# Will this change to a Trainium2 kernel pass its check?

The kernel runs 3 model parts in a row (falcon, hunyuan, whisper) on the 8 cores of one Trainium2 chip. It is written with Tile and Bass and kept as a source tree under src/, which a build step joins into one file. The check builds it, runs it in the instruction-level simulator with the race detector on, and compares the outputs with a reference. The source before the change passes.

## The change

~~~diff
--- a/src/common/arena.py
+++ b/src/common/arena.py
@@ -1,6 +1,6 @@
 import math
 import random
-from dataclasses import dataclass
+from dataclasses import dataclass, replace
 import concourse.bass as bass
 ALIGN = 32
 BANK = 2048
@@ -18,10 +18,12 @@
     at: int
     banks: int = 1
     bufs: int = 1
-def pack(bufs, stages, limit=SBUF_BYTES, tries=3000):
+def single(bufs):
+    return [replace(b, name=f"{b.name}#{i}", bufs=1) for b in bufs for i in range(b.bufs)]
+def pack(bufs, stages, limit=SBUF_BYTES, tries=1500):
     order = {s: i for i, s in enumerate(stages)}
     spans = {b.name: (order[b.first], order[b.last]) for b in bufs}
-    sizes = {b.name: -(-b.size // ALIGN) * ALIGN * b.bufs for b in bufs}
+    sizes = {b.name: -(-b.size // ALIGN) * ALIGN for b in bufs}
     dice = random.Random(0)
     weight = {b: sizes[b] * (100 if spans[b] == (0, len(stages) - 1) else 1) for b in sizes}
     best = None
@@ -50,20 +52,22 @@
         self.bufs = {b.name: b for b in bufs}
         self.banks = {b.name: b for b in banks}
         assert len(self.bufs) == len(bufs) and len(self.banks) == len(banks), "arena: a name is used twice"
-        self.where = pack(bufs, stages)
+        self.where = pack(single(bufs), stages)
+        self.turn = dict.fromkeys(self.bufs, 0)
         self.sbuf = stack.enter_context(tc.tile_pool(name="arena", bufs=1))
         self.psum = stack.enter_context(tc.tile_pool(name="banks", bufs=1, space=bass.MemoryType.PSUM))
     def tile(self, name, shape, dtype):
         b = self.bufs[name]
-        size = -(-b.size // ALIGN) * ALIGN
-        return _view(self.sbuf, name, shape, dtype, size, b.bufs, self.where[name])
+        slot = f"{name}#{self.turn[name] % b.bufs}"
+        self.turn[name] += 1
+        return _view(self.sbuf, slot, shape, dtype, -(-b.size // ALIGN) * ALIGN, 1, self.where[slot])
     def bank(self, name, shape, dtype):
         b = self.banks[name]
         return _view(self.psum, name, shape, dtype, b.banks * BANK, b.bufs, b.at * BANK)
 def _view(pool, name, shape, dtype, size, bufs, offset):
     count = math.prod(shape[1:])
     assert count * dtype_size(dtype) <= size, f"arena: {name} {shape} does not fit {size} bytes"
-    label = name.replace(".", "_")
+    label = name.replace(".", "_").replace("#", "_")
     flat = pool.tile([128, size // dtype_size(dtype)], dtype, name=label, tag=label, bufs=bufs, offset=offset)
     names = "abcd"[: len(shape) - 1]
     spread = f"p ({' '.join(names)}) -> p {' '.join(names)}"
--- a/src/common/stream.py
+++ b/src/common/stream.py
@@ -46,7 +46,8 @@
     def issue(self, count):
         for _ in range(count):
             load = self.next_load()
-            assert load, "stream: no load or no slot"
+            if not load:
+                return
             for where, src in load.parts:
                 self.fill(where(load.view), src)
     def fill(self, part, src):
--- a/src/falcon/plan.py
+++ b/src/falcon/plan.py
@@ -23,7 +23,7 @@
     Buf("f.mix", C.TT * 128 * 2, "f.attn0", "f.attn1", bufs=2),
     Buf("f.mixT", 2048, "f.attn0", "f.out"),
     *(Buf(f"f.mixG{n}", 2048, "f.norm", "f.out") for n in range(2)),
-    Buf("f.xo", 4096, "f.attn0", "f.out"),
+    Buf("f.xo", 4096, "f.qkv", "f.out"),
     *(Buf(f"f.x2{c}", 2048, "f.out", "f.end" if c < 2 else "h.norm") for c in range(4)),
     Buf("f.xn2", 4096, "f.norm2", "f.norm2"),
     Buf("f.h2T", 2 * 4096, "f.out", "f.up"),
--- a/src/hunyuan/config.py
+++ b/src/hunyuan/config.py
@@ -7,7 +7,7 @@
 HD = 88
 COLS = MINE * HD
 FF = 6144
-FF_CORE = FF // 2
+FF_CORE = FF // 8
 FT = FF_CORE // 128
 MEM, MD = 256, 1024
 MK = MD // 128
@@ -22,8 +22,8 @@
 SHARDS = {
     **{f"hunyuan_w_{n}": (None, ALL) for n in ("mod", "q", "k", "v", "ck", "cv")},
     **{f"hunyuan_b_{n}": (ALL,) for n in ("mod", "q", "k", "v", "ck", "cv")},
-    "hunyuan_w_up": (None, "hbm"),
-    "hunyuan_b_up": ("hbm",),
-    "hunyuan_w_down": ("hbm", None),
+    "hunyuan_w_up": (None, ALL),
+    "hunyuan_b_up": (ALL,),
+    "hunyuan_w_down": (ALL, None),
 }
 
--- a/src/hunyuan/mlp.py
+++ b/src/hunyuan/mlp.py
@@ -1,68 +1,65 @@
-from src.common.exchange import swap_with_pair
-from src.common.pipeline import contract, expand
+from src.common.exchange import all_gather, all_to_all
+from src.common.matmul import accumulate
+from src.common.transpose import leave
 from src.common.types import ACT, ALU, BF, F32
 from src.hunyuan import config as C
-def plan_loads(env):
-    up, down, plan = env.ins["hunyuan_w_up"], env.ins["hunyuan_w_down"], env.stream.plan
-    env.kept["h.w_up"] = [plan([128, C.KT, 256], up[:, 256 * m : 256 * m + 256].rearrange("(k p) c -> p k c", p=128)) for m in range(C.FT // 2)]
-    env.kept["h.w_down"] = [
-        [plan([128, 8, c.stop - c.start], down[1024 * m : 1024 * m + 1024, c].rearrange("(k p) c -> p k c", p=128)) for m in range(C.FT // 8)]
-        for c in C.CHUNKS
-    ]
-def up(env, first, last):
+GROUPS = ((1, 5), (5, 8))
+def load(env):
+    up, down = env.ins["hunyuan_w_up"], env.ins["hunyuan_w_down"]
+    w = env.kept["h.w_up"] = env.tile("h.wup", [128, C.KT, C.FF_CORE], BF)
+    env.stream.fill(w[:], up.rearrange("(k p) c -> p k c", p=128))
+    w = env.kept["h.w_down"] = env.tile("h.wdown", [128, C.FT, C.D], BF)
+    env.stream.fill(w[:], down.rearrange("(m p) c -> p m c", p=128))
+def gather(env):
     kept = env.kept
-    h2T, cols = kept["h.h2T"], kept["h.cols"]
-    if first == 0:
-        kept["h.hid"] = env.tile("h.hid", [128, C.FT, 2, C.N], BF)
-    hid = kept["h.hid"]
-    banks = [env.bank("h.up", [128, 2, C.N], F32)[:] for _ in range(2)]
-    expand(
-        env, kept["h.w_up"], banks, range(first, last), 2,
-        lhsT=lambda load, t, k: load[:, k, 128 * (t % 2) : 128 * (t % 2) + 128],
-        rhs=[h2T[:, :, k, :] for k in range(C.KT)],
-        out=lambda t: hid[:, t, :, :],
-        func=ACT.Gelu_apprx_tanh,
-        bias=lambda t: cols["b_up"][:, t : t + 1],
-        refills=lambda t: t % 2,
-    )
-def down(env, i, first, last):
+    h2G = kept["h.h2G"] = env.tile("h.h2G", [128, 8, C.KT, C.N], BF)
+    all_gather(env, h2G[:].rearrange("p r k t -> p r (k t)"), kept["h.h2T"][:].rearrange("p k t -> p (k t)"), "R p f -> S p R f")
+def hidden(env, t, out, rhs, bank):
+    kept = env.kept
+    n = out.shape[1:]
+    ps = env.bank(bank, [128, *n], F32)
+    accumulate(env, ps[:], [(kept["h.w_up"][:, k, 128 * t : 128 * t + 128], rhs(k)) for k in range(C.KT)])
+    env.nc.scalar.activation(out=out, in_=ps[:], func=ACT.Gelu_apprx_tanh, bias=kept["h.cols"]["b_up"][:, t : t + 1])
+def steps(env):
+    kept = env.kept
+    h2G = kept["h.h2G"]
+    hid = kept["h.hid"] = env.tile("h.hid", [128, C.FT, 8, C.N], BF)
+    for a, b in GROUPS:
+        for t in range(C.FT):
+            hidden(env, t, hid[:, t, a:b, :], lambda k: h2G[:, a:b, k, :], "h.up")
+            yield 0.55 * (b - a)
+    part = kept["h.part"] = env.tile("h.part", [C.N, 8, C.D], BF)
+    for b in range(8):
+        for i, c in enumerate(C.CHUNKS):
+            ps = env.bank("h.dn", [C.N, c.stop - c.start], F32)
+            units = (lambda m: kept["w.hid0"][:, m, :]) if b == 0 else (lambda m: hid[:, m, b, :])
+            accumulate(env, ps[:], [(units(m), kept["h.w_down"][:, m, c]) for m in range(C.FT)])
+            leave(env, part[:, b, c], ps[:], on_act=(b + i) % 2)
+            yield 1.6
+    parts = kept["h.parts"] = env.tile("h.parts", [C.N, 8, C.D], BF)
+    all_to_all(env, parts[:], part[:], "R p S f -> S p R f")
+class Filler:
+    def __init__(self, env):
+        self.steps, self.over = steps(env), 0.0
+    def __call__(self, us):
+        us -= self.over
+        while us > 0:
+            took = next(self.steps, None)
+            if took is None:
+                us = 0.0
+                break
+            us -= took
+        self.over = -us
+def finish(env):
     nc, kept = env.nc, env.kept
-    hid, gate, c = kept["h.hid"], kept["h.m5"], C.CHUNKS[i]
-    width = c.stop - c.start
-    if first == 0:
-        kept["h.dn"] = env.bank("h.dn", [C.N, 2, 512], F32)
-    ps = kept["h.dn"]
-    begin = [(ps[:, 1, 0:width], *env.rows.pair("h.down", C.N, c))] if first == 0 else []
-    def sums(load, t):
-        return [(ps[:, who, 0:width], hid[:, t, 1 - who, :], load[:, t % 8, :], who == 1) for who in range(2)]
-    def empty(s, step):
-        part = kept[f"h.part{i}"] = env.tile(f"h.part{i}", [C.N, width], BF)
-        ff = kept[f"h.ff{i}"] = env.tile(f"h.ff{i}", [C.N, width], F32)
-        s.wait(nc.vector, "pe", step)
-        s.step("dve", nc.vector.tensor_tensor(out=part[:], in0=ps[:, 0, 0:width], in1=gate[:, c], op=ALU.mult), part, ps, gate)
-        s.step("dve", nc.vector.tensor_tensor(out=ff[:], in0=ps[:, 1, 0:width], in1=gate[:, c], op=ALU.mult), ff, ps, gate)
-    contract(env, kept["h.w_down"][i], 8, range(first, last), C.FT - 1, begin, sums, lambda t: int(t % 8 == 7), empty if last == C.FT else None)
-def close(env, i):
-    nc, kept, c = env.nc, env.kept, C.CHUNKS[i]
-    width = c.stop - c.start
-    got = env.tile(f"h.got{i}", [C.N, width], BF)
-    swap_with_pair(env, got[:], kept[f"h.part{i}"][:])
-    ff = kept[f"h.ff{i}"]
-    nc.vector.tensor_tensor(out=ff[:], in0=ff[:], in1=kept["h.x2"][:, c], op=ALU.add)
-    y1 = env.tile(f"h.y1{i}", [C.N, width], BF)
-    nc.vector.tensor_tensor(out=y1[:], in0=ff[:], in1=got[:], op=ALU.add)
-    kept.setdefault("h.y1", []).append(y1)
-class Filler:
-    UP, DOWN = 1.1, 0.55
-    def __init__(self, env):
-        self.env, self.at, self.step = env, -1, 0
-    def __call__(self, us):
-        while us > 0.3 and self.at < len(C.CHUNKS):
-            cost = self.UP if self.at < 0 else self.DOWN
-            last = min(C.FT, self.step + max(1, round(us / cost)))
-            us -= cost * (last - self.step)
-            up(self.env, self.step, last) if self.at < 0 else down(self.env, self.at, self.step, last)
-            self.step = last
-            if last == C.FT:
-                self.at, self.step = self.at + 1, 0
+    x2, gate, parts = kept["h.x2"], kept["h.m5"], kept["h.parts"]
+    kept["h.y1"] = []
+    for i, c in enumerate(C.CHUNKS):
+        ps = env.bank("h.dn", [C.N, c.stop - c.start], F32)
+        accumulate(env, ps[:], [env.rows.pair("h.down", C.N, c)] + [(env.consts.ident[: C.N, : C.N], parts[:, r, c]) for r in range(8)])
+        ff = env.tile("h.ff", [C.N, c.stop - c.start], F32)
+        nc.vector.tensor_tensor(out=ff[:], in0=ps[:], in1=gate[:, c], op=ALU.mult)
+        y1 = env.tile(f"h.y1{i}", [C.N, c.stop - c.start], BF)
+        nc.vector.tensor_tensor(out=y1[:], in0=ff[:], in1=x2[:, c], op=ALU.add)
+        kept["h.y1"].append(y1)
 
--- a/src/hunyuan/out.py
+++ b/src/hunyuan/out.py
@@ -1,4 +1,3 @@
-from src.common.exchange import swap_with_pair
 from src.common.headnorm import head_rms
 from src.common.matmul import accumulate
 from src.common.norms import RowStats
@@ -76,20 +75,15 @@
     x2 = kept["h.x2"] = env.tile("h.x2", [C.N, C.D], F32)
     stats = kept["h.stats"] = RowStats(env, "h.ln", C.N, len(C.CHUNKS))
     ps = [env.bank(f"h.o{i}", [C.N, c.stop - c.start], F32) for i, c in enumerate(C.CHUNKS)]
-    groups = [(None, [env.rows.pair("h.co", C.N, c) for c in C.CHUNKS])]
-    groups += [(kept["h.w_co"][k // 2] if j == n - 1 else None, [(mixT[:, k + j, :], kept["h.w_co"][k // 2][:, j, c]) for c in C.CHUNKS]) for k, n in SLOTS for j in range(n)]
-    for i, (used_up, group) in enumerate(groups):
+    groups = [[env.rows.pair("h.co", C.N, c) for c in C.CHUNKS]]
+    groups += [[(mixT[:, k + j, :], kept["h.w_co"][k // 2][:, j, c]) for c in C.CHUNKS] for k, n in SLOTS for j in range(n)]
+    for i, group in enumerate(groups):
         for out, (lhsT, rhs) in zip(ps, group):
             nc.tensor.matmul(out[:], lhsT=lhsT, rhs=rhs, start=i == 0, stop=i == len(groups) - 1)
-        if used_up:
-            env.stream.release(used_up)
-            env.stream.issue(1)
     for i, (out, c) in enumerate(zip(ps, C.CHUNKS)):
         nc.vector.tensor_tensor(out=x2[:, c], in0=out[:], in1=kept["h.x1"][:, c], op=ALU.add)
         stats.add(i, x2[:, c])
 def norm2(env):
-    h2T = env.tile("h.h2T", [128, 2, C.KT, C.N], BF)
-    shifted(env, env.kept["h.x2"][:], env.kept["h.stats"].finish(C.EPS), 3, lambda k: h2T[:, 0, k, :])
-    swap_with_pair(env, h2T[:, 1, :, :], h2T[:, 0, :, :])
-    env.kept["h.h2T"] = h2T
+    h2T = env.kept["h.h2T"] = env.tile("h.h2T", [128, C.KT, C.N], BF)
+    shifted(env, env.kept["h.x2"][:], env.kept["h.stats"].finish(C.EPS), 3, lambda k: h2T[:, k, :])
 
--- a/src/hunyuan/plan.py
+++ b/src/hunyuan/plan.py
@@ -12,7 +12,7 @@
     Buf("h.modrows", 512, "f.up", "f.down"),
     Buf("h.modcols", 192, "f.up", "h.norm2"),
     Buf("h.m2", 4 * C.D, "h.attn", "h.out"),
-    Buf("h.m5", 4 * C.D, "h.attn", "w.out2"),
+    Buf("h.m5", 4 * C.D, "h.attn", "w.end"),
     Buf("h.mem", 4096, "f.out", "f.out"),
     Buf("h.memT", 4096, "f.out", "f.norm2"),
     Buf("h.ck", 1024, "f.norm2", "f.up"),
@@ -47,12 +47,15 @@
     Buf("h.cmix", 2 * C.D, "h.cross", "h.co"),
     Buf("h.cmixT", C.KT * C.N * 2, "h.co", "h.co"),
     Buf("h.x2", 4 * C.D, "h.co", "w.end"),
-    Buf("h.h2T", 2 * C.KT * C.N * 2, "h.out", "w.self"),
-    Buf("h.hid", C.FT * 2 * C.N * 2, "w.head", "w.out2"),
-    *(Buf(f"h.part{i}", 1024, "w.head", "w.end") for i in range(3)),
-    *(Buf(f"h.ff{i}", 2048, "w.head", "w.end") for i in range(3)),
-    *(Buf(f"h.got{i}", 1024, "h.norm2", "w.end") for i in range(3)),
-    *(Buf(f"h.y1{i}", 1024, "w.out2", "w.end") for i in range(3)),
+    Buf("h.h2T", C.KT * C.N * 2, "h.norm2", "w.self"),
+    Buf("h.wup", 2 * C.KT * C.FF_CORE, "h.co", "w.out"),
+    Buf("h.wdown", 2 * C.FT * C.D, "h.co", "w.out2"),
+    Buf("h.h2G", 16 * C.KT * C.N, "h.out", "w.out"),
+    Buf("h.hid", 16 * C.FT * C.N, "w.head", "w.out2"),
+    Buf("h.part", 16 * C.D, "w.out", "w.mlp"),
+    Buf("h.parts", 16 * C.D, "w.out", "w.mlp"),
+    Buf("h.ff", 2048, "w.mlp", "w.mlp", bufs=2),
+    *(Buf(f"h.y1{i}", 1024, "w.mlp", "w.end") for i in range(3)),
 ]
 BANKS = [
     Bank("h.vps", 0),
@@ -77,6 +80,6 @@
     Bank("h.cC", 2, banks=2, bufs=2),
     Bank("h.cpv", 0, bufs=2),
     Bank("h.up", 0, bufs=2),
-    Bank("h.dn", 0, banks=2),
+    Bank("h.dn", 0, bufs=2),
 ]
 
--- a/src/schedule.py
+++ b/src/schedule.py
@@ -33,7 +33,7 @@
 STAGES = [*f_plan.STAGES, *h_plan.STAGES, *w_plan.STAGES]
 def buffers():
     first, last = STAGES[0], STAGES[-1]
-    shared = [*consts.bufs(first, last), *biasrows.bufs(first, last), *stream.bufs(first, last, "f.qkv", "f.down")]
+    shared = [*consts.bufs(first, last), *biasrows.bufs(first, last), *stream.bufs(first, "h.co", "f.qkv", "f.down")]
     return [*shared, *f_plan.BUFS, *h_plan.BUFS, *w_plan.BUFS]
 def arena(tc, stack):
     return Arena(tc, stack, buffers(), [*f_plan.BANKS, *h_plan.BANKS, *w_plan.BANKS], STAGES)
@@ -43,7 +43,6 @@
     f_mlp.plan_loads(env)
     h_qkv.plan_loads(env)
     h_out.plan_loads(env)
-    h_mlp.plan_loads(env)
 def run(env):
     consts.build(env)
     env.stream = Stream(env)
@@ -137,17 +136,17 @@
         env.stream.issue(6)
         h_cross.run(env, filler)
         run_all(filler)
-        w_head.load(env)
+        h_mlp.load(env)
         h_out.cross_out(env)
         run_all(w_mem.piece(env, 5))
         w_attn.operands(env)
         h_out.norm2(env)
         w_head.take(env)
+        h_mlp.gather(env)
         w_attn.load_self(env)
         w_out.load(env)
         w_attn.load_cross(env)
-        fill = h_mlp.Filler(env)
-        fill(6)
+    fill = h_mlp.Filler(env)
     with pe_order(env, POOL_):
         w_layer.run(env, fill)
 
--- a/src/whisper/head.py
+++ b/src/whisper/head.py
@@ -1,21 +1,11 @@
-import concourse.bass as bass
 from src.common.exchange import all_gather, all_to_all, from_rank0
 from src.common.matmul import accumulate
 from src.common.norms import from_stats
-from src.common.types import ACT, ALU, BF, CORES, DVE_, F32
+from src.common.types import ALU, BF, CORES, DVE_, F32
 from src.hunyuan import config as H
+from src.hunyuan import mlp
 from src.whisper import config as C
 from src.whisper.out import WITH_STATS
-UNITS = 768
-UT = UNITS // 128
-def load(env):
-    quarter = env.nc.sync.partition_id() // 2
-    up = env.ins["hunyuan_w_up"].rearrange("(k p) c -> p k c", p=128)
-    down = env.ins["hunyuan_w_down"].rearrange("(m p) c -> p m c", p=128)
-    hu = env.kept["w.hu"] = env.tile("w.hu", [128, H.KT, UNITS], BF)
-    env.stream.fill(hu[:], up[:, :, bass.ds(quarter * UNITS, UNITS)])
-    hd = env.kept["w.hd"] = env.tile("w.hd", [128, UT, C.D], BF)
-    env.stream.fill(hd[:], down[:, bass.ds(quarter * UT, UT), 0 : C.D])
 def begin(env):
     nc = env.nc
     flag = env.kept["w.flag"] = env.tile("w.flag", [C.N, 1], F32)
@@ -26,25 +16,20 @@
 def take(env):
     kept = env.kept
     h0T = kept["w.h0T"] = env.tile("w.h0T", [128, H.KT, C.N], BF)
-    from_rank0(env, h0T[:], kept["h.h2T"][:, 0, :, :])
-    bias = kept["w.hbias"] = env.tile("w.hbias", [128, UT], F32)
-    quarter = env.nc.vector.partition_id() // 2
-    env.nc.vector.tensor_copy(out=bias[:], in_=kept["h.cols"]["b_up"][:, bass.ds(quarter * UT, UT)])
+    from_rank0(env, h0T[:], kept["h.h2T"][:])
     x2 = kept["w.x2"] = env.tile("w.x2", [C.N, C.D], F32)
     env.nc.gpsimd.tensor_scalar(out=x2[:], in0=kept["h.x2"][:, 0 : C.D], scalar1=kept["w.flag"][:, 0:1], scalar2=None, op0=ALU.mult)
 def hidden(env):
     kept = env.kept
-    hid = kept["w.hid0"] = env.tile("w.hid0", [128, UT, C.N], BF)
-    for t in range(UT):
-        ps = env.bank("w.hup", [128, C.N], F32)
-        accumulate(env, ps[:], [(kept["w.hu"][:, k, 128 * t : 128 * t + 128], kept["w.h0T"][:, k, :]) for k in range(H.KT)])
-        env.nc.scalar.activation(out=hid[:, t, :], in_=ps[:], func=ACT.Gelu_apprx_tanh, bias=kept["w.hbias"][:, t : t + 1])
+    hid = kept["w.hid0"] = env.tile("w.hid0", [128, H.FT, C.N], BF)
+    for t in range(H.FT):
+        mlp.hidden(env, t, hid[:, t, :], lambda k: kept["w.h0T"][:, k, :], "w.hup")
 def outputs(env):
     nc, kept = env.nc, env.kept
     ps = env.bank("w.hdn", [C.N, C.D], F32)
     for c in C.CHUNKS:
         pairs = [env.rows.pair("h.down", C.N, c, scale=kept["w.eighth"])]
-        pairs += [(kept["w.hid0"][:, m, :], kept["w.hd"][:, m, c]) for m in range(UT)]
+        pairs += [(kept["w.hid0"][:, m, :], kept["h.w_down"][:, m, c]) for m in range(H.FT)]
         accumulate(env, ps[:, c], pairs)
     part = env.tile("w.hpart", [C.N, 8, C.PART], BF)
     for i, engine in ((0, nc.gpsimd), (1, nc.vector)):
--- a/src/whisper/layer.py
+++ b/src/whisper/layer.py
@@ -4,32 +4,29 @@
 from src.whisper import attn, head, mlp, out
 def run(env, fill):
     head.hidden(env)
-    fill(1)
     head.outputs(env)
     fill(8)
     own, x, stats = head.share(env)
     mlp.load(env)
-    fill(11)
+    fill(7)
     hT = out.norm(env, x, "a", stats())
     fill(1)
     mixG = attn.self_attention(env, hT, fill)
-    fill(7)
+    fill(6)
     own, x, stats = out.project(env, mixG, 0, own, fill)
-    fill(7)
+    fill(6)
     hT = out.norm(env, x, "c", stats())
-    other.close(env, 0)
     mixG = attn.cross_attention(env, hT, fill)
     fill(6)
     own, x, stats = out.project(env, mixG, 1, own, fill)
     fill(100)
-    for i in range(3):
-        if i:
-            other.close(env, i)
     hT = out.norm(env, x, "m", stats())
     hid = mlp.hidden(env, hT)
+    other.finish(env)
+    part = mlp.outputs(env, hid)
     for i in range(3):
         finish.send(env, i)
-    with behind_loads(env, hid):
+    with behind_loads(env, part):
         finish.store(env)
-    mlp.outputs(env, hid, own)
+    mlp.share(env, part, own)
 
--- a/src/whisper/mlp.py
+++ b/src/whisper/mlp.py
@@ -21,7 +21,7 @@
     hidT = env.tile("w.hidT", [128, C.FT, C.N], BF)
     blocks(env, hidT, hid, C.FT)
     return hidT
-def outputs(env, hidT, own):
+def outputs(env, hidT):
     nc, kept = env.nc, env.kept
     ps = env.bank("w.dn", [C.N, C.D], F32)
     for c in C.CHUNKS:
@@ -34,6 +34,9 @@
     nc.vector.tensor_copy(out=part[:, 4:8, :], in_=ps[:, C.D // 2 :].rearrange("p (s c) -> p s c", s=4))
     parts = env.tile("w.parts", [C.N, 8, C.PART], BF)
     all_to_all(env, parts[:], part[:], "R p S f -> S p R f")
+    return parts
+def share(env, parts, own):
+    nc = env.nc
     ps = env.bank("w.sum", [C.N, C.PART], F32)
     accumulate(env, ps[:], [(env.consts.ident[: C.N, : C.N], parts[:, r, :]) for r in range(8)])
     y2 = env.tile("w.y2", [C.N, C.PART], BF)
--- a/src/whisper/plan.py
+++ b/src/whisper/plan.py
@@ -13,8 +13,6 @@
     *(Buf(f"w.yG{i}", 32 * (C.PART + 6), first, last) for i, (first, last) in enumerate((("w.self", "w.cross"), ("w.cross", "w.mlp")))),
     Buf("w.own", 4 * (C.PART + 6), "w.head", "w.out"),
     *(Buf(f"w.own{i}", 4 * (C.PART + 6), "w.out", "w.end") for i in range(2)),
-    Buf("w.hu", 2 * 11 * 768, "h.co", "w.head"),
-    Buf("w.hd", 2 * 6 * C.D, "h.co", "w.head"),
     Buf("w.wqk", 4 * C.KT * C.COLS, "h.norm2", "w.self"),
     Buf("w.wv", 2 * C.KT * C.COLS, "h.norm2", "w.self"),
     Buf("w.wout", 4 * C.KT * C.PART, "h.norm2", "w.out2"),
@@ -23,9 +21,8 @@
     Buf("w.wdown", 2 * C.FT * C.D, "w.self", "w.mlp"),
     Buf("w.flag", 32, "f.out", "w.head"),
     Buf("w.h0T", 2 * 11 * C.N, "h.out", "w.head"),
-    Buf("w.hbias", 32, "w.head", "w.head"),
     Buf("w.x2", 4 * C.D, "w.head", "w.head"),
-    Buf("w.hid0", 2 * 6 * C.N, "w.head", "w.head"),
+    Buf("w.hid0", 2 * 6 * C.N, "w.head", "w.out2"),
     Buf("w.gated", 2 * C.D, "w.head", "w.head", bufs=2),
     Buf("w.hpart", 2 * C.D, "w.head", "w.self"),
     Buf("w.hparts", 2 * C.D, "h.out", "w.self"),
~~~

## Review

This look asks how run defines fill, what surrounds the changed calls, and in which order the stages run.

~~~text
$ cat -n src/schedule.py | sed -n '80,159p'
80	    w_head.begin(env)
81	    with pe_order(env):
82	        f_out.first_half(env)
83	        env.stream.issue(4)
84	        h_mem.turn(env)
85	        f_out.run(env)
86	        mod = h_mod.run(env)
87	        next(mod)
88	        weave(f_out.norm(env), mod)
89	        run_all(mod)
90	        with behind_loads(env, env.kept["f.h2T"][:, 1, :, :]):
91	            env.stream.issue(4)
92	        h_mod.share(env)
93	        mem = h_mem.run(env)
94	        next(mem)
95	        env.stream.issue(1)
96	        f_mlp.up(env, 0, 4)
97	        run_all(mem)
98	        f_mlp.up(env, 4, 32)
99	        h_mod.fetch(env)
100	        f_mlp.down(env, 0)
101	        for i in (0, 1, 2):
102	            w_mem.fetch(env, i)
103	        h_qkv.operands(env)
104	        h_norm.begin(env)
105	        f_mlp.finish(env, 0)
106	        h_norm.add(env, 0)
107	        h_norm.add(env, 1)
108	        f_mlp.down(env, 1)
109	        f_mlp.down(env, 2, 0, 24, refill=False)
110	        h_mod.columns(env)
111	        f_mlp.finish(env, 1)
112	        h_norm.add(env, 2)
113	        h_norm.run(env)
114	        f_mlp.down(env, 2, 24, 32, refill=False)
115	        f_mlp.finish(env, 2)
116	        for i in (0, 1):
117	            run_all(w_mem.piece(env, i))
118	            w_mem.fetch(env, i + 3)
119	        with behind_sends(env, env.kept["h.hG"]):
120	            f_finish.run(env)
121	        with behind_loads(env, env.kept["h.hG"]):
122	            env.stream.issue(4)
123	        h_qkv.run(env)
124	        env.stream.issue(2)
125	        with behind_loads(env, env.kept["h.q"][0]):
126	            f_finish.store(env)
127	        h_mod.gates(env)
128	        h_cross.operands(env)
129	        h_attn.run(env)
130	        run_all(w_mem.piece(env, 2))
131	        w_mem.fetch(env, 5)
132	        h_out.run(env)
133	        run_all(w_mem.piece(env, 3))
134	        filler = w_mem.piece(env, 4, on_act=False)
135	        h_out.turn(env)
136	        h_out.cross_q(env)
137	        env.stream.issue(6)
138	        h_cross.run(env, filler)
139	        run_all(filler)
140	        w_head.load(env)
141	        h_out.cross_out(env)
142	        run_all(w_mem.piece(env, 5))
143	        w_attn.operands(env)
144	        h_out.norm2(env)
145	        w_head.take(env)
146	        w_attn.load_self(env)
147	        w_out.load(env)
148	        w_attn.load_cross(env)
149	        fill = h_mlp.Filler(env)
150	        fill(6)
151	    with pe_order(env, POOL_):
152	        w_layer.run(env, fill)
~~~

Line 149 defined fill inside the first pe_order block; the diff moves that definition ahead of the block at line 151 and drops fill(6), so the name remains defined. This look asks how the arena places buffers and how a name with several slots is handled.

~~~text
$ cat -n src/common/arena.py | sed -n '1,75p'
1	import math
2	import random
3	from dataclasses import dataclass
4	import concourse.bass as bass
5	ALIGN = 32
6	BANK = 2048
7	SBUF_BYTES = 212_800
8	@dataclass(frozen=True)
9	class Buf:
10	    name: str
11	    size: int
12	    first: str
13	    last: str
14	    bufs: int = 1
15	@dataclass(frozen=True)
16	class Bank:
17	    name: str
18	    at: int
19	    banks: int = 1
20	    bufs: int = 1
21	def pack(bufs, stages, limit=SBUF_BYTES, tries=3000):
22	    order = {s: i for i, s in enumerate(stages)}
23	    spans = {b.name: (order[b.first], order[b.last]) for b in bufs}
24	    sizes = {b.name: -(-b.size // ALIGN) * ALIGN * b.bufs for b in bufs}
25	    dice = random.Random(0)
26	    weight = {b: sizes[b] * (100 if spans[b] == (0, len(stages) - 1) else 1) for b in sizes}
27	    best = None
28	    for _ in range(tries):
29	        tried = {b: w * (1 + (best is not None) * (dice.random() - 0.5)) for b, w in weight.items()}
30	        where = _place(sorted(sizes, key=lambda b: (-tried[b], b)), sizes, spans)
31	        peak = max(where[b] + sizes[b] for b in where)
32	        if best is None or peak <= best[0]:
33	            best, weight = (peak, where), tried
34	        if peak <= limit:
35	            break
36	    assert best[0] <= limit, f"arena: needs {best[0]} bytes of {limit}"
37	    return best[1]
38	def _place(names, sizes, spans):
39	    placed, where = [], {}
40	    for name in names:
41	        (lo, hi), size, at = spans[name], sizes[name], 0
42	        for start, end, first, last in sorted(placed):
43	            if first <= hi and lo <= last and start < at + size and at < end:
44	                at = end
45	        placed.append((at, at + size, lo, hi))
46	        where[name] = at
47	    return where
48	class Arena:
49	    def __init__(self, tc, stack, bufs, banks, stages):
50	        self.bufs = {b.name: b for b in bufs}
51	        self.banks = {b.name: b for b in banks}
52	        assert len(self.bufs) == len(bufs) and len(self.banks) == len(banks), "arena: a name is used twice"
53	        self.where = pack(bufs, stages)
54	        self.sbuf = stack.enter_context(tc.tile_pool(name="arena", bufs=1))
55	        self.psum = stack.enter_context(tc.tile_pool(name="banks", bufs=1, space=bass.MemoryType.PSUM))
56	    def tile(self, name, shape, dtype):
57	        b = self.bufs[name]
58	        size = -(-b.size // ALIGN) * ALIGN
59	        return _view(self.sbuf, name, shape, dtype, size, b.bufs, self.where[name])
60	    def bank(self, name, shape, dtype):
61	        b = self.banks[name]
62	        return _view(self.psum, name, shape, dtype, b.banks * BANK, b.bufs, b.at * BANK)
63	def _view(pool, name, shape, dtype, size, bufs, offset):
64	    count = math.prod(shape[1:])
65	    assert count * dtype_size(dtype) <= size, f"arena: {name} {shape} does not fit {size} bytes"
66	    label = name.replace(".", "_")
67	    flat = pool.tile([128, size // dtype_size(dtype)], dtype, name=label, tag=label, bufs=bufs, offset=offset)
68	    names = "abcd"[: len(shape) - 1]
69	    spread = f"p ({' '.join(names)}) -> p {' '.join(names)}"
70	    return flat[0 : shape[0], 0:count].rearrange(spread, **dict(zip(names, shape[1:])))
71	def dtype_size(dtype):
72	    return 2 if "bfloat16" in str(dtype) else 4
~~~

The placement in src/common/arena.py respects stage spans, and the added single gives each slot its own offset. This look asks how loads are planned, issued, released and filled in the stream.

~~~text
$ cat -n src/common/stream.py | sed -n '1,75p'
1	from collections import deque
2	from src.common.arena import Buf
3	from src.common.types import BF
4	SLOT = 8192
5	SLOTS = 8
6	MORE = 10
7	def bufs(first, last, more_from, more_until):
8	    return [Buf(f"w.slot{i}", SLOT, *((first, last) if i < SLOTS else (more_from, more_until))) for i in range(MORE)]
9	class Load:
10	    def __init__(self, shape, parts, limit):
11	        self.shape, self.parts, self.limit = shape, parts, limit
12	        self.slot = self.view = None
13	        self.section, self.count = None, 0
14	    def take(self, slot, tile):
15	        count = 1
16	        for n in self.shape[1:]:
17	            count *= n
18	        names = "abcd"[: len(self.shape) - 1]
19	        flat = tile[0 : self.shape[0], 0:count]
20	        self.slot = slot
21	        self.view = flat.rearrange(f"p ({' '.join(names)}) -> p {' '.join(names)}", **dict(zip(names, self.shape[1:])))
22	    def __getitem__(self, index):
23	        return self.view[index]
24	class Stream:
25	    def __init__(self, env):
26	        self.env = env
27	        self.tiles = {}
28	        self.loaded = [env.tc.alloc_semaphore(f"loaded{i}") for i in range(MORE)]
29	        self.free, self.pending = deque(range(MORE)), deque()
30	    def plan(self, shape, *parts, slots=SLOTS):
31	        parts = [p if isinstance(p, tuple) else (lambda view: view, p) for p in parts]
32	        self.pending.append(Load(shape, parts, slots))
33	        return self.pending[-1]
34	    def next_load(self):
35	        slots = [s for s in self.free if self.pending and s < self.pending[0].limit]
36	        if not slots:
37	            return None
38	        load, slot = self.pending.popleft(), slots[0]
39	        self.free.remove(slot)
40	        if slot not in self.tiles:
41	            self.tiles[slot] = self.env.tile(f"w.slot{slot}", [128, SLOT // 2], BF)
42	        load.take(slot, self.tiles[slot])
43	        return load
44	    def release(self, *loads):
45	        self.free.extend(load.slot for load in loads)
46	    def issue(self, count):
47	        for _ in range(count):
48	            load = self.next_load()
49	            assert load, "stream: no load or no slot"
50	            for where, src in load.parts:
51	                self.fill(where(load.view), src)
52	    def fill(self, part, src):
53	        self.env.nc.sync.dma_start(out=part, in_=src)
~~~

Line 45 of src/common/stream.py returns slots to free, and each slot tile is created once at line 41. This look asks which instructions the exchange helpers issue, on which queues, and which semaphores order them.

~~~text
$ cat -n src/common/exchange.py | sed -n '1,80p'
1	import itertools
2	import concourse.bass as bass
3	from concourse.replica_groups import get_cc_xor_peer_info
4	from concourse.libnrt import get_dma_mask_from_physical, logical_to_physical_core_id
5	from src.common.types import CORES, SP_
6	_COUNT = itertools.count()
7	def all_gather(env, dst, src, repeat, sizes=None):
8	    _broadcast(env, dst, src, repeat=repeat, sizes=sizes)
9	def all_to_all(env, dst, src, rearrange, sizes=None):
10	    _broadcast(env, dst, src, rearrange=rearrange, sizes=sizes)
11	def _broadcast(env, dst, src, **how):
12	    nc, tc = env.nc, env.tc
13	    arrived, sent = _semaphores(tc)
14	    done = {}
15	    with tc.tile_critical(done=done):
16	        send = nc.gpsimd.remote_dma_broadcast_einops(dst, src, remote_sem=arrived, local_sem=sent, **how)
17	        done |= {(arrived, send.ins.remote_sem_inc()): [_whole(dst)], (sent, nc.gpsimd.remote_dma_broadcast_local_sem_inc): [_whole(src)]}
18	def swap_with_pair(env, dst, src):
19	    nc, tc = env.nc, env.tc
20	    arrived, sent = _semaphores(tc)
21	    with tc.tile_critical(done={(arrived, 16): [_whole(dst)], (sent, 16): [_whole(src)]}):
22	        for arm in nc.gpsimd.switch_core_id(n=128):
23	            to = get_cc_xor_peer_info(arm.logical, 1)
24	            nc.gpsimd.remote_dma(dst, src, remote_sem=arrived, local_sem=sent, pid=to.peer_pid, routing_id=to.peer_routing_id, dma_engine_mask=to.peer_dma_mask)
25	def _whole(ap):
26	    return ap.tensor.ap()
27	def _semaphores(tc):
28	    count = next(_COUNT)
29	    return tc.alloc_semaphore(f"arrived{count}"), tc.alloc_semaphore(f"sent{count}")
30	def to_rank0(env, whole, pieces):
31	    nc, tc = env.nc, env.tc
32	    arrived, sent = _semaphores(tc)
33	    count = len(pieces(0))
34	    src = _whole(pieces(0)[0][1])
35	    done = {(sent, 16 * count): [src]}
36	    with tc.tile_critical(done=done):
37	        for arm in nc.gpsimd.switch_core_id(n=128):
38	            rank = arm.logical % CORES
39	            pid, rid, mask = _route(arm, 0)
40	            for dst, piece in pieces(rank):
41	                nc.gpsimd.remote_dma(dst, piece, remote_sem=arrived, local_sem=sent, pid=pid, routing_id=rid, dma_engine_mask=mask)
42	            _add(nc, sent, (16 - _bits(mask)) * count)
43	            total = sum(_bits(_route_mask(arm, r)) for r in range(CORES)) * count
44	            if rank:
45	                _add(nc, arrived, total)
46	        done[(arrived, total)] = [_whole(whole)]
47	def from_rank0(env, dst, src):
48	    nc, tc = env.nc, env.tc
49	    arrived, sent = _semaphores(tc)
50	    with tc.tile_critical(done={(arrived, 2): [_whole(dst)], (sent, 16): [_whole(src)]}):
51	        for arm in nc.gpsimd.switch_core_id(n=128):
52	            if arm.logical % CORES:
53	                _add(nc, sent, 16)
54	                continue
55	            free, sends = 0xFFFF, []
56	            routes = sorted((_route(arm, r) for r in range(CORES)), key=lambda route: _bits(route[2]))
57	            for pid, rid, mask in routes:
58	                engines = [b for b in range(16) if mask & free & (1 << b)][:2]
59	                mine = sum(1 << b for b in engines)
60	                free &= ~mine
61	                sends.append(bass.RemoteDMATransfer(dma_engine_mask=mine, src=bass.Src(src), dst=bass.Dst(dst, rid=rid, pnc=pid, write_sem=arrived)))
62	            nc.gpsimd.remote_dma_fused(sends, local_sem=sent)
63	def _add(nc, sem, n):
64	    if n:
65	        nc.gpsimd.sem_inc(sem, n)
66	def store_on_rank0(env, pairs):
67	    for arm in env.tc.SwitchCoreId([SP_], n=128):
68	        if arm.logical % CORES == 0:
69	            for out, whole in pairs:
70	                env.nc.sync.dma_start(out=out, in_=whole)
71	def _physical(arm, rank):
72	    return logical_to_physical_core_id(arm.logical - arm.logical % CORES + rank)
73	def _route(arm, rank):
74	    there = _physical(arm, rank)
75	    return there % CORES, arm.pa.rid, get_dma_mask_from_physical(arm.pa.phys, there)
76	def _route_mask(arm, sender):
77	    return get_dma_mask_from_physical(_physical(arm, sender), arm.pa.phys)
78	def _bits(mask):
79	    return bin(mask).count("1")
~~~

The exchange lines showed one pair of semaphores per exchange, so counts are not shared between exchanges. The schedule lines showed fill passed into w_layer.run. This look asks which tiles src/whisper/plan.py places, with their stages and banks, for the overlap check of the changed spans.

~~~text
$ cat -n src/whisper/plan.py | sed -n '1,80p'
1	from src.common.arena import Bank, Buf
2	from src.whisper import config as C
3	STAGES = ["w.head", "w.self", "w.out", "w.cross", "w.out2", "w.mlp", "w.end"]
4	BUFS = [
5	    Buf("w.vrows", 256, "f.qkv", "f.qkv"),
6	    Buf("w.vcols", 512, "f.qkv", "w.mlp"),
7	    Buf("w.wckv", 4 * C.KT * C.COLS, "f.out", "h.co"),
8	    Buf("w.mem", 4 * C.D, "f.down", "h.co", bufs=3),
9	    Buf("w.memT", C.KT * 512, "f.end", "h.co", bufs=2),
10	    Buf("w.ck", C.MINE * C.MEM * 2, "f.out", "w.cross"),
11	    Buf("w.cv", C.MT * C.MINE * (C.HD + 1) * 2, "f.out", "w.cross"),
12	    Buf("w.eighth", 32, "f.qkv", "w.mlp"),
13	    *(Buf(f"w.yG{i}", 32 * (C.PART + 6), first, last) for i, (first, last) in enumerate((("w.self", "w.cross"), ("w.cross", "w.mlp")))),
14	    Buf("w.own", 4 * (C.PART + 6), "w.head", "w.out"),
15	    *(Buf(f"w.own{i}", 4 * (C.PART + 6), "w.out", "w.end") for i in range(2)),
16	    Buf("w.hu", 2 * 11 * 768, "h.co", "w.head"),
17	    Buf("w.hd", 2 * 6 * C.D, "h.co", "w.head"),
18	    Buf("w.wqk", 4 * C.KT * C.COLS, "h.norm2", "w.self"),
19	    Buf("w.wv", 2 * C.KT * C.COLS, "h.norm2", "w.self"),
20	    Buf("w.wout", 4 * C.KT * C.PART, "h.norm2", "w.out2"),
21	    Buf("w.wcq", 2 * C.KT * C.COLS, "h.norm2", "w.cross"),
22	    Buf("w.wup", 2 * C.KT * C.FF_CORE, "w.self", "w.mlp"),
23	    Buf("w.wdown", 2 * C.FT * C.D, "w.self", "w.mlp"),
24	    Buf("w.flag", 32, "f.out", "w.head"),
25	    Buf("w.h0T", 2 * 11 * C.N, "h.out", "w.head"),
26	    Buf("w.hbias", 32, "w.head", "w.head"),
27	    Buf("w.x2", 4 * C.D, "w.head", "w.head"),
28	    Buf("w.hid0", 2 * 6 * C.N, "w.head", "w.head"),
29	    Buf("w.gated", 2 * C.D, "w.head", "w.head", bufs=2),
30	    Buf("w.hpart", 2 * C.D, "w.head", "w.self"),
31	    Buf("w.hparts", 2 * C.D, "h.out", "w.self"),
32	    Buf("w.xown", 2 * C.PART, "w.head", "w.self"),
33	    Buf("w.xG", 32 * (C.PART + 6), "w.head", "w.self"),
34	    Buf("w.ln.stats", 96, "w.self", "w.mlp"),
35	    Buf("w.ln.mv", 32, "w.self", "w.mlp", bufs=2),
36	    Buf("w.xn", 2 * C.D, "w.self", "w.mlp"),
37	    Buf("w.hT", C.KT * C.N * 2, "w.self", "w.mlp", bufs=2),
38	    Buf("w.qk", 4 * C.COLS, "w.self", "w.cross"),
39	    *(Buf(f"w.qT{i}", C.MINE * C.N * 2, "h.norm2", "w.cross") for i in range(2)),
40	    Buf("w.kT", C.MINE * C.N * 2, "h.norm2", "w.self"),
41	    Buf("w.v", C.MINE * (C.HD + 1) * 2, "h.norm2", "w.self"),
42	    *(Buf(f"w.mz{i}", C.MINE * C.AUG * 2, "h.norm2", "w.cross") for i in range(2)),
43	    Buf("w.p", C.MINE * C.N * 2, "w.self", "w.self"),
44	    Buf("w.cp", 8 * C.N, "w.cross", "w.cross", bufs=4),
45	    Buf("w.rec", 32, "w.self", "w.cross", bufs=2),
46	    Buf("w.mix", 2 * C.COLS, "w.self", "w.out2", bufs=2),
47	    *(Buf(f"w.mixG{i}", 16 * C.COLS, first, last) for i, (first, last) in enumerate((("w.head", "w.out"), ("w.out", "w.out2")))),
48	    Buf("w.mixall", 2 * C.D, "w.out", "w.out2"),
49	    Buf("w.mixT", C.KT * C.N * 2, "w.out", "w.out2"),
50	    Buf("w.hid", 2 * C.FF_CORE, "w.mlp", "w.mlp"),
51	    Buf("w.hidT", C.FT * C.N * 2, "w.mlp", "w.mlp"),
52	    Buf("w.part", 2 * C.D, "w.mlp", "w.end"),
53	    Buf("w.parts", 2 * C.D, "w.out2", "w.end"),
54	    Buf("w.y2", 2 * C.PART, "w.end", "w.end"),
55	    Buf("w.y2G", 2 * C.D, "w.mlp", "w.end"),
56	]
57	BANKS = [
58	    Bank("w.vps", 7),
59	    Bank("w.mtr", 6),
60	    Bank("w.mm", 7),
61	    Bank("w.hup", 2, bufs=2),
62	    Bank("w.hdn", 4, banks=3),
63	    Bank("w.hsum", 7),
64	    Bank("w.tr", 2, bufs=2),
65	    Bank("w.tr4", 2, bufs=4),
66	    Bank("w.qk", 6),
67	    Bank("w.vv", 7),
68	    Bank("w.qT", 2),
69	    Bank("w.s", 3),
70	    Bank("w.row", 4),
71	    Bank("w.sT", 5),
72	    Bank("w.pv", 6),
73	    Bank("w.o", 7),
74	    Bank("w.cA", 2, banks=3, bufs=2),
75	    Bank("w.cC", 2, bufs=3),
76	    Bank("w.cpv", 6),
77	    Bank("w.up", 2, banks=2),
78	    Bank("w.dn", 4, banks=3),
79	    Bank("w.sum", 7),
80	]
~~~

The schedule lines did not show the Hunyuan placement. This look asks which tiles and banks src/hunyuan/plan.py gives, with their spans, for comparison with the new h.wup, h.wdown, h.h2G, h.hid, h.part and h.parts.

~~~text
$ cat -n src/hunyuan/plan.py | sed -n '1,80p'
1	from src.common.arena import Bank, Buf
2	from src.hunyuan import config as C
3	STAGES = ["h.norm", "h.qkv", "h.attn", "h.out", "h.cq", "h.cross", "h.co", "h.norm2"]
4	BUFS = [
5	    Buf("h.vrows", 256, "f.qkv", "f.qkv"),
6	    Buf("h.vcols", 256, "f.qkv", "w.self"),
7	    Buf("h.gain", 32, "f.qkv", "h.qkv"),
8	    Buf("h.silu", 64, "f.norm2", "f.norm2", bufs=3),
9	    Buf("h.wmod", 2 * C.KT * C.MOD, "f.attn1", "f.norm2"),
10	    Buf("h.bmod", 2112, "f.norm2", "f.norm2"),
11	    Buf("h.modrow", 4224, "f.norm2", "f.up"),
12	    Buf("h.modrows", 512, "f.up", "f.down"),
13	    Buf("h.modcols", 192, "f.up", "h.norm2"),
14	    Buf("h.m2", 4 * C.D, "h.attn", "h.out"),
15	    Buf("h.m5", 4 * C.D, "h.attn", "w.out2"),
16	    Buf("h.mem", 4096, "f.out", "f.out"),
17	    Buf("h.memT", 4096, "f.out", "f.norm2"),
18	    Buf("h.ck", 1024, "f.norm2", "f.up"),
19	    Buf("h.cv", 712, "f.norm2", "f.up"),
20	    Buf("h.ckG", 8192, "f.out", "h.cross"),
21	    Buf("h.cvG", 8 * 712, "f.out", "h.cross"),
22	    Buf("h.rms.sq", 1408, "f.norm2", "h.qkv", bufs=2),
23	    Buf("h.rms.ss", 64, "f.norm2", "h.qkv", bufs=3),
24	    Buf("h.rms.out", 704, "f.norm2", "h.qkv", bufs=2),
25	    Buf("h.rms2.sq", C.D, "h.cq", "h.cq", bufs=2),
26	    Buf("h.rms2.ss", 32, "h.cq", "h.cq", bufs=2),
27	    Buf("h.rms2.out", C.D // 2, "h.cq", "h.cq", bufs=2),
28	    Buf("h.ln.stats", 96, "f.down", "h.norm2", bufs=2),
29	    Buf("h.ln.mv", 32, "f.down", "h.norm2", bufs=2),
30	    Buf("h.xn", 2 * C.D, "h.norm", "h.norm2"),
31	    Buf("h.hT", C.KT * C.N * 2, "h.norm", "h.norm"),
32	    Buf("h.hG", 8 * C.KT * C.N * 2, "f.norm2", "h.qkv"),
33	    *(Buf(f"h.{n}{h}", C.T * 2, "h.norm", "h.co" if (n, h) == ("q", 0) else "h.attn") for n in "qk" for h in range(C.MINE)),
34	    Buf("h.v", 8 * C.MINE * (C.HD + 1) * 2, "h.norm", "h.attn"),
35	    *(Buf(f"h.mz{i}", 3 * C.AUG * 2, "h.norm", "h.attn") for i in range(3)),
36	    Buf("h.p", 8 * C.T, "h.attn", "h.attn", bufs=3),
37	    Buf("h.rec", 32, "h.attn", "h.cross", bufs=2),
38	    Buf("h.mix", C.QT * C.HD * 2, "h.attn", "h.attn", bufs=2),
39	    Buf("h.mixT", 8 * C.MINE * C.N * 2, "h.norm", "h.out"),
40	    Buf("h.mixG", 8 * C.MINE * C.N * 2, "h.norm", "h.out"),
41	    Buf("h.x1", 4 * C.D, "h.out", "h.co"),
42	    Buf("h.x1b", 2 * C.D, "h.out", "h.cq"),
43	    Buf("h.x1T", C.KT * C.N * 2, "h.out", "h.cq"),
44	    Buf("h.cq", C.HEADS * C.N * 2, "h.attn", "h.cross"),
45	    Buf("h.cmz0", C.HEADS * C.AUG * 2, "h.attn", "h.cross"),
46	    Buf("h.cp", 8 * C.N * 2, "h.cross", "h.cross", bufs=4),
47	    Buf("h.cmix", 2 * C.D, "h.cross", "h.co"),
48	    Buf("h.cmixT", C.KT * C.N * 2, "h.co", "h.co"),
49	    Buf("h.x2", 4 * C.D, "h.co", "w.end"),
50	    Buf("h.h2T", 2 * C.KT * C.N * 2, "h.out", "w.self"),
51	    Buf("h.hid", C.FT * 2 * C.N * 2, "w.head", "w.out2"),
52	    *(Buf(f"h.part{i}", 1024, "w.head", "w.end") for i in range(3)),
53	    *(Buf(f"h.ff{i}", 2048, "w.head", "w.end") for i in range(3)),
54	    *(Buf(f"h.got{i}", 1024, "h.norm2", "w.end") for i in range(3)),
55	    *(Buf(f"h.y1{i}", 1024, "w.out2", "w.end") for i in range(3)),
56	]
57	BANKS = [
58	    Bank("h.vps", 0),
59	    Bank("h.mod", 4, bufs=2),
60	    Bank("h.mtr", 6, bufs=2),
61	    Bank("h.ckv", 6, bufs=2),
62	    Bank("h.ctr", 6, bufs=2),
63	    Bank("h.tr", 0, bufs=2),
64	    Bank("h.qk", 2, bufs=2),
65	    Bank("h.vv", 4, bufs=2),
66	    Bank("h.qkT", 0, bufs=2),
67	    Bank("h.sA", 4, banks=2, bufs=2),
68	    Bank("h.sC", 2, bufs=2),
69	    Bank("h.pv", 0),
70	    Bank("h.row", 1),
71	    Bank("h.mt", 1),
72	    *(Bank(f"h.o{i}", 2 + i) for i in range(3)),
73	    Bank("h.cqps", 2, bufs=2),
74	    Bank("h.cqT", 4, bufs=2),
75	    Bank("h.cA", 2, banks=2, bufs=2),
76	    Bank("h.crow", 0, banks=2),
77	    Bank("h.cC", 2, banks=2, bufs=2),
78	    Bank("h.cpv", 0, bufs=2),
79	    Bank("h.up", 0, bufs=2),
80	    Bank("h.dn", 0, banks=2),
~~~

The lines showed that receive buffers open at early stages, and that h.vcols ends at w.self while h.h2G and h.wup of the change end at w.out. Hazards named: h.vcols read late; h.part, h.parts placed over older tenants; remote writes arriving before a peer is done; stream spans; banks 0-1. Where do the fill calls fall in src/whisper/layer.py?

~~~text
$ cat -n src/whisper/layer.py | sed -n '1,40p'
1	from src.common.order import behind_loads
2	from src.hunyuan import finish
3	from src.hunyuan import mlp as other
4	from src.whisper import attn, head, mlp, out
5	def run(env, fill):
6	    head.hidden(env)
7	    fill(1)
8	    head.outputs(env)
9	    fill(8)
10	    own, x, stats = head.share(env)
11	    mlp.load(env)
12	    fill(11)
13	    hT = out.norm(env, x, "a", stats())
14	    fill(1)
15	    mixG = attn.self_attention(env, hT, fill)
16	    fill(7)
17	    own, x, stats = out.project(env, mixG, 0, own, fill)
18	    fill(7)
19	    hT = out.norm(env, x, "c", stats())
20	    other.close(env, 0)
21	    mixG = attn.cross_attention(env, hT, fill)
22	    fill(6)
23	    own, x, stats = out.project(env, mixG, 1, own, fill)
24	    fill(100)
25	    for i in range(3):
26	        if i:
27	            other.close(env, i)
28	    hT = out.norm(env, x, "m", stats())
29	    hid = mlp.hidden(env, hT)
30	    for i in range(3):
31	        finish.send(env, i)
32	    with behind_loads(env, hid):
33	        finish.store(env)
34	    mlp.outputs(env, hid, own)
~~~

The last lines did not yet give the fill amounts inside the attention functions. This look asks how many units self_attention hands to fill, and where its tiles are created.

~~~text
$ cat -n src/whisper/attn.py | sed -n '1,80p'
1	from src.common import softmax
2	from src.common.exchange import all_gather
3	from src.common.order import one_behind
4	from src.common.transpose import leave
5	from src.common.types import ALU, BF, F32
6	from src.whisper import config as C
7	from src.whisper.mem import load_heads
8	def load_self(env):
9	    env.kept["w.w_qk"], env.kept["w.w_v"] = load_heads(env, "w.wqk", "q", "k"), load_heads(env, "w.wv", "v")
10	def load_cross(env):
11	    env.kept["w.w_cq"] = load_heads(env, "w.wcq", "cq")
12	def _heads_T(env, name, x, count):
13	    ps = env.bank("w.qT", [C.HD, count, C.N], BF)
14	    for h in range(count):
15	        env.nc.tensor.transpose(out=ps[:, h, :], in_=x[:, C.HD * h : C.HD * h + C.HD], identity=env.consts.ident[: C.N, : C.N])
16	    return ps
17	def _gathered(env, mix, which):
18	    mixG = env.tile(f"w.mixG{which}", [C.N, 8, C.COLS], BF)
19	    all_gather(env, mixG[:], mix[:].rearrange("p h d -> p (h d)"), "R p f -> S p R f")
20	    return mixG
21	def operands(env):
22	    nc, kept = env.nc, env.kept
23	    kept["w.mz"] = softmax.MaxColumns(env, "w.mz", [C.N, C.MINE, C.AUG], 2)
24	    kept["w.q"] = [env.tile(f"w.qT{i}", [128, C.MINE, C.N], BF) for i in range(2)]
25	    k_ = kept["w.k"] = env.tile("w.kT", [128, C.MINE, C.N], BF)
26	    for t in (*kept["w.q"], k_):
27	        nc.gpsimd.memset(t[C.ROW_MAX : 128], 0.0)
28	    nc.gpsimd.memset(k_[C.ROW_MAX : C.AUG], 1.0)
29	    v = kept["w.v"] = env.tile("w.v", [C.N, C.MINE, C.HD + 1], BF)
30	    nc.gpsimd.memset(v[:, :, C.HD : C.HD + 1], 1.0)
31	def self_attention(env, hT, fill):
32	    nc, kept, c = env.nc, env.kept, env.consts
33	    v = kept["w.v"]
34	    ps = env.bank("w.qk", [C.N, 2, C.COLS], F32)
35	    pv = env.bank("w.vv", [C.N, C.MINE, C.HD], F32)
36	    vflat = pv[:].rearrange("p h d -> p (h d)")
37	    for out, side in ((ps[:].rearrange("p i c -> p (i c)"), slice(0, 2 * C.COLS)), (vflat, slice(2 * C.COLS, 3 * C.COLS))):
38	        bias, row = env.rows.pair("w.qkv", C.N, side)
39	        nc.tensor.matmul(out, lhsT=bias, rhs=row, start=True, stop=False)
40	    for k in range(C.KT):
41	        last = k == C.KT - 1
42	        nc.tensor.matmul(ps[:], lhsT=hT[:, k, :], rhs=kept["w.w_qk"][:, :, k, :], start=False, stop=last)
43	        nc.tensor.matmul(vflat, lhsT=hT[:, k, :], rhs=kept["w.w_v"][:, 0, k, :], start=False, stop=last)
44	    qk = env.tile("w.qk", [C.N, 2, C.COLS], BF)
45	    nc.vector.tensor_scalar(out=qk[:, 0, :], in0=ps[:, 0, :], scalar1=C.SCALE, scalar2=None, op0=ALU.mult)
46	    nc.scalar.copy(out=qk[:, 1, :], in_=ps[:, 1, :])
47	    nc.scalar.copy(out=v[:, :, 0 : C.HD], in_=pv[:])
48	    q, k_, mz = kept["w.q"][0], kept["w.k"], kept["w.mz"].next()
49	    fill(0.6)
50	    pt = _heads_T(env, "w.qT", qk[:].rearrange("p i c -> p (i c)"), 2 * C.MINE)
51	    leave(env, q[0 : C.HD], pt[:, 0 : C.MINE, :])
52	    leave(env, k_[0 : C.HD], pt[:, C.MINE :, :], on_act=True)
53	    fill(0.6)
54	    s = env.bank("w.s", [C.N, C.MINE, C.N], F32)
55	    for h in range(C.MINE):
56	        nc.tensor.matmul(s[:, h, :], lhsT=q[:, h, :], rhs=k_[:, h, :], start=True, stop=False)
57	        nc.tensor.matmul(s[:, h, :], lhsT=c.ident[: C.N, : C.N], rhs=c.mask_qk[: C.N, : C.N], start=False, stop=True)
58	    softmax.neg_max(env, mz[:, :, C.ROW_MAX], s[:])
59	    fill(0.6)
60	    softmax.rows_of(env, "w.row", mz, C.MINE, C.N, C.ROW_MAX, q[C.ROW_MAX : C.AUG, :, :].rearrange("p h t -> p (h t)"))
61	    fill(0.6)
62	    sT = env.bank("w.sT", [C.N, C.MINE, C.N], F32)
63	    for h in range(C.MINE):
64	        nc.tensor.matmul(sT[:, h, :], lhsT=k_[:, h, :], rhs=q[:, h, :], start=True, stop=False)
65	        nc.tensor.matmul(sT[:, h, :], lhsT=c.ident[: C.N, : C.N], rhs=c.mask_kq[: C.N, : C.N], start=False, stop=True)
66	    p = env.tile("w.p", [C.N, C.MINE, C.N], BF)
67	    softmax.exp(env, p[:], sT[:])
68	    fill(0.6)
69	    po = env.bank("w.pv", [C.N, C.MINE, C.HD + 1], F32)
70	    for h in range(C.MINE):
71	        nc.tensor.matmul(po[:, h, :], lhsT=p[:, h, :], rhs=v[:, h, :], start=True, stop=True)
72	    mix = env.tile("w.mix", [C.N, C.MINE, C.HD], BF)
73	    softmax.divide(env, mix[:], po[:], env.tile("w.rec", [128, 4], F32))
74	    return _gathered(env, mix, 0)
75	def cross_attention(env, hT, fill):
76	    nc, kept = env.nc, env.kept
77	    ck, cv = kept["w.ck"], kept["w.cv"]
78	    ps = env.bank("w.qk", [C.N, C.COLS], F32)
79	    bias, row = env.rows.pair("w.cqv", C.N, slice(0, C.COLS))
80	    nc.tensor.matmul(ps[:], lhsT=bias, rhs=row, start=True, stop=False)
~~~

The last lines did not give the fill amounts inside project. This look asks how much src/whisper/out.py hands to fill, and around which exchange.

~~~text
$ cat -n src/whisper/out.py | sed -n '1,80p'
1	from src.common.exchange import all_gather
2	from src.common.matmul import accumulate
3	from src.common.norms import center_scale, from_stats
4	from src.common.transpose import leave, to_columns
5	from src.common.types import ALU, BF, F32
6	from src.whisper import config as C
7	WITH_STATS = C.PART + 6
8	def load(env):
9	    w = env.kept["w.w_out"] = env.tile("w.wout", [128, 2, C.KT, C.PART], BF)
10	    for i, n in enumerate(("o", "co")):
11	        env.stream.fill(w[:, i, :, :], env.ins[f"whisper_w_{n}"].rearrange("(k p) c -> p k c", p=128))
12	def norm(env, x, name, mv):
13	    cols = env.kept["w.cols"]
14	    xn = env.tile("w.xn", [C.N, 8, C.PART], BF)
15	    for half in (slice(0, 4), slice(4, 8)):
16	        center_scale(env, xn[:, half, :], x[:, half, :], mv, C.N)
17	    xn = xn[:].rearrange("p r c -> p (r c)")
18	    hT = env.tile("w.hT", [128, C.KT, C.N], BF)
19	    for k in range(C.KT):
20	        to_columns(env, "w.tr4", hT[:, k, :], [xn[:, 128 * k : 128 * k + 128]], cols[f"g_{name}"][:, k : k + 1], cols[f"b_{name}"][:, k : k + 1], on_act=k % 2)
21	    return hT
22	def blocks(env, out, x, count):
23	    for b in range(0, count, 5):
24	        ps = env.bank("w.tr", [128, 5, C.N], BF)
25	        for i in range(5):
26	            env.nc.tensor.transpose(out=ps[:, i, :], in_=x[:, 128 * (b + i) : 128 * (b + i) + 128], identity=env.consts.ident[: C.N, : C.N])
27	        leave(env, out[:, b : b + 5, :], ps[:], on_act=b > 0)
28	def project(env, mixG, which, x, fill):
29	    nc, kept = env.nc, env.kept
30	    both = mixG[:].rearrange("p (g i) c -> p g i c", i=2)
31	    mix = env.tile("w.mixall", [C.N, 4, 5 * C.HD], BF)
32	    nc.vector.tensor_copy(out=mix[:, :, 0 : C.COLS], in_=both[:, :, 0, :])
33	    nc.scalar.copy(out=mix[:, :, C.COLS :], in_=both[:, :, 1, C.HD :])
34	    mixT = env.tile("w.mixT", [128, C.KT, C.N], BF)
35	    blocks(env, mixT, mix[:].rearrange("p g c -> p (g c)"), C.KT)
36	    fill(0.6)
37	    ps = env.bank("w.o", [C.N, C.PART], F32)
38	    pairs = [env.rows.pair("w.out", C.N, slice(C.PART * which, C.PART * which + C.PART))]
39	    pairs += [(mixT[:, k, :], kept["w.w_out"][:, which, k, :]) for k in range(C.KT)]
40	    accumulate(env, ps[:], pairs)
41	    own = env.tile(f"w.own{which}", [C.N, WITH_STATS], F32)
42	    nc.vector.tensor_tensor(out=own[:, 0 : C.PART], in0=ps[:], in1=x, op=ALU.add)
43	    nc.vector.bn_stats(out=own[:, C.PART :], in_=own[:, 0 : C.PART])
44	    every = env.tile(f"w.yG{which}", [C.N, 8, WITH_STATS], F32)
45	    all_gather(env, every[:], own[:], "R p f -> S p R f")
46	    return own[:, 0 : C.PART], every[:, :, 0 : C.PART], lambda: from_stats(env, "w.ln", every[:, :, C.PART :], C.N, C.EPS)
~~~

Fill sums before project 0 are 8+7+1+5*0.6+6=25, against 13.2+9.9=23.1 for the up steps (6 at 0.55*4, 6 at 0.55*3), so the last b_up read and the first h.part tile fall after self_attention and before w.out tiles. The exchange that precedes norm2 decides what a peer may still hold when h.h2G arrives. This look asks where src/hunyuan/attn.py sends its mixture.

~~~text
$ cat -n src/hunyuan/attn.py | sed -n '1,80p'
1	from src.common import softmax
2	from src.common.exchange import all_to_all
3	from src.common.transpose import leave
4	from src.common.types import BF, F32
5	from src.hunyuan import config as C
6	from src.hunyuan.qkv import SENT
7	CUTS = ((0, 512), (512, C.T))
8	Q = C.T // 2
9	QT = Q // 128
10	UNITS = [(h, half) for h in range(C.MINE) for half in range(2)]
11	def run(env):
12	    mixT = env.kept["h.mixT"]
13	    state = [dict() for _ in UNITS]
14	    steps = {"s": _scores, "w": _weights, "v": _values}
15	    for step in "s0 s1 w0 s2 v0 w1 s3 v1 m0 w2 v2 w3 v3 m1".split():
16	        n = int(step[1])
17	        if step[0] == "m":
18	            _turn(env, n, mixT)
19	        else:
20	            steps[step[0]](env, *UNITS[n], state[n])
21	    flat = lambda t: t.rearrange("p s h t -> p s (h t)")
22	    all_to_all(env, flat(env.kept["h.mixG"][0:SENT]), flat(mixT[:]), "R p S f -> S p R f")
23	def _scores(env, h, half, unit):
24	    q, k = env.kept["h.q"][h], env.kept["h.k"][h]
25	    mz = unit["mz"] = env.kept["h.mz"].next()
26	    for i in range(QT):
27	        at = Q * half + 128 * i
28	        ps = env.bank("h.sA", [128, C.T], F32)
29	        for a, b in CUTS:
30	            env.nc.tensor.matmul(ps[:, a:b], lhsT=q[:, at : at + 128], rhs=k[:, a:b], start=True, stop=True)
31	        softmax.neg_max(env, mz[:, i, C.ROW_MAX : C.ROW_MAX + 1], ps[:])
32	def _weights(env, h, half, unit):
33	    q, k = env.kept["h.q"][h], env.kept["h.k"][h]
34	    side = slice(Q * half, Q * half + Q)
35	    softmax.rows_of(env, "h.row", unit["mz"], QT, 128, C.ROW_MAX, q[C.ROW_MAX : C.AUG, side])
36	    p = unit["p"] = env.tile("h.p", [C.N, 8, Q], BF)
37	    for j in range(8):
38	        ps = env.bank("h.sC", [C.N, Q], F32)
39	        env.nc.tensor.matmul(ps[:], lhsT=k[:, C.N * j : C.N * j + C.N], rhs=q[:, side], start=True, stop=True)
40	        softmax.exp(env, p[:, j, :], ps[:])
41	def _values(env, h, half, unit):
42	    p, v = unit["p"], env.kept["h.v"]
43	    if half == 0:
44	        env.kept[f"h.mix{h}"] = env.tile("h.mix", [128, C.QT, C.HD], BF)
45	    po = env.bank("h.pv", [128, QT, C.HD + 1], F32)
46	    for i in range(QT):
47	        for j in range(8):
48	            env.nc.tensor.matmul(po[:, i, :], lhsT=p[:, j, 128 * i : 128 * i + 128], rhs=v[:, j, h, :], start=j == 0, stop=j == 7)
49	    mix = env.kept[f"h.mix{h}"]
50	    softmax.divide(env, mix[:, QT * half : QT * half + QT, :], po[:], env.tile("h.rec", [128, 4], F32))
51	def _turn(env, h, mixT):
52	    pt = env.bank("h.mt", [C.HD, C.T], BF)
53	    for i in range(C.QT):
54	        env.nc.tensor.transpose(out=pt[:, 128 * i : 128 * i + 128], in_=env.kept[f"h.mix{h}"][:, i, :], identity=env.consts.ident[:])
55	    leave(env, mixT[0 : C.HD, :, h, :], pt[:].rearrange("p (s t) -> p s t", s=8), on_act=True)
~~~

h.h2G opens at h.out after the mixture exchange. The first part of cross_attention did not show its fill calls. This look asks for the rest of them, since the sum before fill(100) decides when the h.parts exchange of the change is sent.

~~~text
$ cat -n src/whisper/attn.py | sed -n '80,130p'
80	    nc.tensor.matmul(ps[:], lhsT=bias, rhs=row, start=True, stop=False)
81	    for k in range(C.KT):
82	        nc.tensor.matmul(ps[:], lhsT=hT[:, k, :], rhs=kept["w.w_cq"][:, 0, k, :], start=False, stop=k == C.KT - 1)
83	    qn = env.tile("w.qk", [C.N, C.COLS], BF)
84	    nc.vector.tensor_scalar(out=qn[:], in0=ps[:], scalar1=C.SCALE, scalar2=None, op0=ALU.mult)
85	    fill(0.6)
86	    q, mz = kept["w.q"][1], kept["w.mz"].next()
87	    leave(env, q[0 : C.HD], _heads_T(env, "w.qT", qn, C.MINE)[:])
88	    for h in range(C.MINE):
89	        s = env.bank("w.cA", [C.N, C.MEM], F32)
90	        for a in range(0, C.MEM, 512):
91	            nc.tensor.matmul(s[:, a : a + 512], lhsT=q[:, h, :], rhs=ck[:, h, a : a + 512], start=True, stop=True)
92	        softmax.neg_max(env, mz[:, h, C.ROW_MAX : C.ROW_MAX + 1], s[:])
93	        fill(1.1)
94	    softmax.rows_of(env, "w.row", mz, C.MINE, C.N, C.ROW_MAX, q[C.ROW_MAX : C.AUG, :, :].rearrange("p h t -> p (h t)"))
95	    fill(0.6)
96	    mix = env.tile("w.mix", [C.N, C.MINE, C.HD], BF)
97	    po = env.bank("w.cpv", [C.N, C.MINE, C.HD + 1], F32)
98	    def weights(h, g):
99	        sT = env.bank("w.cC", [128, 4 * C.N], F32)
100	        for t in range(4):
101	            k = 128 * (4 * g + t)
102	            nc.tensor.matmul(sT[:, C.N * t : C.N * t + C.N], lhsT=ck[:, h, k : k + 128], rhs=q[:, h, :], start=True, stop=True)
103	        p = env.tile("w.cp", [128, 4 * C.N], BF)
104	        softmax.exp(env, p[:], sT[:])
105	        return p
106	    def values(p, h, g):
107	        for t in range(4):
108	            nc.tensor.matmul(po[:, h, :], lhsT=p[:, C.N * t : C.N * t + C.N], rhs=cv[:, 4 * g + t, h, :], start=g == t == 0, stop=g == 2 and t == 3)
109	    one_behind((lambda h=h, g=g: weights(h, g), lambda p, h=h, g=g: values(p, h, g)) for h in range(C.MINE) for g in range(3))
110	    softmax.divide(env, mix[:], po[:], env.tile("w.rec", [128, 4], F32))
111	    return _gathered(env, mix, 1)
~~~

This look asks where h.mixG, h.hG and other early-created receive tiles are created, and for the constants such as N, D and CHUNKS.

~~~text
$ grep -rnE 'kept\["f\.xo"\]|"f\.xo"|tile\("h\.(mixT|mixG|hG|cmz|cq|m2|modcols|ckG)|Vectors\(|MaxColumns\(|C\.N\b =|^(N|MEM|MINE|HD|PART|COLS|CHUNKS|T|D|KT)\b|^[A-Z, ]+= ' src
src/hunyuan/norm.py:6:CUTS = ((0, 512), (512, 1024), (1024, C.D))
src/hunyuan/norm.py:15:    hG = env.tile("h.hG", [128, 8, C.KT, C.N], BF)
src/hunyuan/cross.py:5:GROUPS = 4
src/hunyuan/cross.py:7:    cq = env.kept["h.cq"] = env.tile("h.cq", [128, C.HEADS, C.N], BF)
src/hunyuan/cross.py:9:    env.kept["h.cmz"] = softmax.MaxColumns(env, "h.cmz", [C.N, C.HEADS, C.AUG], 1)
src/hunyuan/config.py:1:T = 768
src/hunyuan/config.py:2:N = 96
src/hunyuan/config.py:3:D = 1408
src/hunyuan/config.py:4:KT = D // 128
src/hunyuan/config.py:5:HEADS = 16
src/hunyuan/config.py:6:MINE = 2
src/hunyuan/config.py:7:HD = 88
src/hunyuan/config.py:8:COLS = MINE * HD
src/hunyuan/config.py:9:FF = 6144
src/hunyuan/config.py:11:FT = FF_CORE // 128
src/hunyuan/config.py:12:MEM, MD = 256, 1024
src/hunyuan/config.py:13:MK = MD // 128
src/hunyuan/config.py:14:MOD = 6 * D // 8
src/hunyuan/config.py:15:EPS = 1e-6
src/hunyuan/config.py:16:SCALE = 0.106600358
src/hunyuan/config.py:18:AUG = 97
src/hunyuan/config.py:19:QT = T // 128
src/hunyuan/config.py:20:CHUNKS = (slice(0, 512), slice(512, 1024), slice(1024, D))
src/hunyuan/config.py:21:ALL = ("core_a", "core_b", "hbm")
src/hunyuan/config.py:22:SHARDS = {
src/hunyuan/mem.py:45:    ckG = env.tile("h.ckG", [128, 8, C.MINE, C.MEM], BF)
src/hunyuan/mlp.py:56:    UP, DOWN = 1.1, 0.55
src/hunyuan/attn.py:7:CUTS = ((0, 512), (512, C.T))
src/hunyuan/attn.py:8:Q = C.T // 2
src/hunyuan/attn.py:9:QT = Q // 128
src/hunyuan/attn.py:10:UNITS = [(h, half) for h in range(C.MINE) for half in range(2)]
src/hunyuan/plan.py:3:STAGES = ["h.norm", "h.qkv", "h.attn", "h.out", "h.cq", "h.cross", "h.co", "h.norm2"]
src/hunyuan/plan.py:4:BUFS = [
src/hunyuan/plan.py:57:BANKS = [
src/hunyuan/mod.py:5:PART = C.MOD // 3
src/hunyuan/mod.py:48:    cols = env.tile("h.modcols", [128, 4, C.KT], F32)
src/hunyuan/qkv.py:12:SENT = 96
src/hunyuan/qkv.py:21:    mixG = env.kept["h.mixG"] = env.tile("h.mixG", [128, 8, C.MINE, C.N], BF)
src/hunyuan/qkv.py:23:    mixT = env.kept["h.mixT"] = env.tile("h.mixT", [SENT, 8, C.MINE, C.N], BF)
src/hunyuan/qkv.py:27:    env.kept |= {"h.q": q, "h.k": k, "h.v": v, "h.mz": MaxColumns(env, "h.mz", [128, 3, C.AUG], 3)}
(114 lines in all)
~~~

The creator of f.xo was not shown. src/hunyuan/config.py gives N = 96, so h.up needs 4*96*4 = 1536 of 2048 bytes. The cross_attention fills are 0.6+3*1.1+0.6. Does the changed kernel pass the check?

## Verdict

1. The change shards the Hunyuan MLP over 8 cores, gathers h.h2G, exchanges h.part, ends the stream slots 0-7 at h.co and places each slot of a buffer alone.
2. Remote writes depend on the stage spans and earlier exchanges.
3. h.h2G opens at h.out; a peer sends it after the exchange at hunyuan/attn.py line 22, behind the attention's own readers of h.q, h.k, h.v and h.p.
4. h.parts opens at w.out. Fills before fill(100) sum to 8+7+1+3+6+0.6+6+4.5+6+0.6 = 42.7, below 23.1+24*1.6 = 61.5, so it is sent after both projections.
5. h.vcols ends at w.self: the up steps sum to 23.1, below the 25 before project 0, so the last bias read precedes w.out tiles.
6. Slots 0-7 end at h.co, where cross_out reads the last load; h.wup and h.wdown open at h.co, so they are disjoint.
7. h.up and h.dn lie in banks 0-1, and the whisper banks start at 2.
8. The shorter pending list reaches issue without a load, which now returns.
9. Open: the random packing of a tight arena was not computed, the gate DMA read of h.hG was not traced against h.h2G, and the creator of f.xo was not seen. The packing risk weighs most; it likely fits.

Forecast: passes.

## The check

~~~text
tile_stack_falcon_hunyuan_whisper.py: 47 modules, 2205 lines
Relative error of output 0 in the simulator: 4.730e-03
Relative error of output 1 in the simulator: 5.085e-03
Relative error of output 2 in the simulator: 7.064e-03
1 passed
~~~

## What the pass rests on

The kernel passed with relative errors of 4.730e-03, 5.085e-03 and 7.064e-03, but the pass does not show which choice it rests on. The early opening of h.h2G at h.out, before any peer can send into it, is tested here. With the span opened only at h.norm2, does the race detector report a remote write on bytes that a slower core still uses?

h.h2G opens at h.out, although the local core creates it only after norm2, because seven peers write into it without waiting for the receiver. The last exchange among all cores before it is the mixture exchange at the end of h.attn. Opened at h.norm2, h.h2G may take bytes of buffers that end at h.co, such as the stream slots with the w_co loads, w.mem or w.memT. A faster peer then writes there while the receiver may still read them, and no semaphore orders the two.

~~~diff
--- a/src/hunyuan/plan.py
+++ b/src/hunyuan/plan.py
@@ -50,7 +50,7 @@
     Buf("h.h2T", C.KT * C.N * 2, "h.norm2", "w.self"),
     Buf("h.wup", 2 * C.KT * C.FF_CORE, "h.co", "w.out"),
     Buf("h.wdown", 2 * C.FT * C.D, "h.co", "w.out2"),
-    Buf("h.h2G", 16 * C.KT * C.N, "h.out", "w.out"),
+    Buf("h.h2G", 16 * C.KT * C.N, "h.norm2", "w.out"),
     Buf("h.hid", 16 * C.FT * C.N, "w.head", "w.out2"),
     Buf("h.part", 16 * C.D, "w.out", "w.mlp"),
     Buf("h.parts", 16 * C.D, "w.out", "w.mlp"),
~~~

Likely a data race: the build should succeed, and the race detector should report RaceCondition between the remote write of h.h2G and an access to a buffer whose span ends at h.co, likely a stream slot.

~~~text
tile_stack_falcon_hunyuan_whisper.py: 47 modules, 2205 lines
E   concourse.bass_interp.WorkerRaceCondition: Worker process crashed during simulation: 2 (exit code 1), 3 (exit code 1), 4 (exit code 1), 5 (exit code 1), 6 (exit code 1), 7 (exit code 1), 8 (exit code 1)
E   Worker 2 raised bass_rust.RaceCondition: Multi-core race on h_h2G_0_6607: prior op issued by core 1, current op issued by core 5 (detected on core 1)
E   WRITE(h_h2G_0_6607) without proper synchronization with prior op READ(h_m2_0_5237) which is core 1 DVE instruction #298, but this WRITE is only synchronized with core 1 DVE instructions through #293.
E   Prior Instruction I-5703 : DVE TensorTensor wait:S[PE_88]>=1595 out=[dt.float32@h_x1_0_5632_set+1024:[[1408, 96], [1, 384]]] in=[dt.float32@h_o2_5637_set:[[512, 96], [1, 384]], dt.float32@h_m2_0_5237_set+1024:[[1408, 96], [1, 384]]] op=AluOpType.mult  update:S[DVE_88]++1 layer=timed_kernel
E   Current Instruction I-6610 :  PL RemoteDMABroadcastHostgenTriggerAnt wait:S[DMAHW4_88]>=224 out=[dt.bfloat16@h_h2G_0_6607_set:[[8448, 128], [1, 8448]]] in=[dt.bfloat16@h_h2T_0_6301_set:[[1056, 128], [1, 1056]]] contiguous_bytes=2112 remote_sem=140 remote_sem_name=arrived13 local_sem_update=SyncUpdate(sync_type='semaphore', id=141, ant_name='sent13', update_mode='sem-add-imm', update_value=16, update_reg=None) src_stride_d=0 src_stride_i=262144 src_stride_j=0 dst_stride_s=2112 dst_stride_i=262144 dst_stride_j=0 dim_i=128 dim_j=1 dst_shared=False cce=0 cce_dtype=0 replica_group_size=8 port_peer_only=False  layer=timed_kernel
E   Prior READ AP: PhysicalAccessPattern(ap=[[1408, 96], [1, 384]], offset=1024, dtype=dt.float32, dynamic_ap_info=None, memref='h_m2_0_5237', memsetref='h_m2_0_5237_set', shape_register=None, bass_ap=None)
E   Current WRITE AP: PhysicalAccessPattern(ap=[[8448, 128], [1, 1056]], offset=5280, dtype=dt.bfloat16, dynamic_ap_info=None, memref='h_h2G_0_6607', memsetref='h_h2G_0_6607_set', shape_register=None, bass_ap=None)
E   Shadow view of prior READ:2338
E   Shadow view of current WRITE:2787
E   Prior Instruction Traceback:
E     File "test_sim_stack_falcon_hunyuan_whisper.py", line 1161, in test_tile_stack_falcon_hunyuan_whisper
E       _rtest()
E     File "test_sim_stack_falcon_hunyuan_whisper.py", line 867, in test_tile_stack_falcon_hunyuan_whisper
E       _ret = tile_stack_falcon_hunyuan_whisper_kernel(tc, ins, outs)
E     File "src/main.py:12, in tile_stack_falcon_hunyuan_whisper_kernel
E       schedule__run(env)
E     File "src/schedule.py:131, in schedule__run
E       hunyuan_out__run(env)
E     File "src/hunyuan/out.py:47, in hunyuan_out__run
E       nc.vector.tensor_tensor(out=x1[:, c], in0=out[:], in1=kept["h.m2"][:, c], op=common_types__ALU.mult)
E   Current Instruction Traceback:
E     File "test_sim_stack_falcon_hunyuan_whisper.py", line 1161, in test_tile_stack_falcon_hunyuan_whisper
E       _rtest()
E     File "test_sim_stack_falcon_hunyuan_whisper.py", line 867, in test_tile_stack_falcon_hunyuan_whisper
E       _ret = tile_stack_falcon_hunyuan_whisper_kernel(tc, ins, outs)
E     File "src/main.py:12, in tile_stack_falcon_hunyuan_whisper_kernel
E       schedule__run(env)
E     File "src/schedule.py:145, in schedule__run
E       hunyuan_mlp__gather(env)
E     File "src/hunyuan/mlp.py:16, in hunyuan_mlp__gather
E       common_exchange__all_gather(env, h2G[:].rearrange("p r k t -> p r (k t)"), kept["h.h2T"][:].rearrange("p k t -> p (k t)"), "R p f -> S p R f")
E     File "src/common/exchange.py:8, in common_exchange__all_gather
E       common_exchange___broadcast(env, dst, src, repeat=repeat, sizes=sizes)
E     File "src/common/exchange.py:16, in common_exchange___broadcast
E       send = nc.gpsimd.remote_dma_broadcast_einops(dst, src, remote_sem=arrived, local_sem=sent, **how)
E     File "concourse/bass.py", line 830, in remote_dma_broadcast_einops
E   (The other workers' errors are in this exception's `raised`, and on stderr.)
1 failed
~~~

## Why

In src/hunyuan/plan.py the change opens h.h2G at h.out, although mlp.gather creates the tile only after norm2. That span overlaps the span of h.m2, which ends at h.out, so the arena keeps their bytes apart. With the span opened at h.norm2 they could share bytes, and the race detector reported core 5's broadcast write of h.h2G as unsynchronized with core 1's DVE read of h.m2 at src/hunyuan/out.py line 47. The two runs differ in this span alone; they do not isolate h.parts, the shortened slots or the packing.

In these runs h.h2G, written by peers, held when opened at h.out and failed when opened at h.norm2; w.h0T, also received after norm2, opens at h.out before and after the change.

Read before the verdict: src/schedule.py:80-159, src/common/arena.py:1-75, src/common/stream.py:1-75, src/common/exchange.py:1-80, src/whisper/plan.py:1-80, src/hunyuan/plan.py:1-80, src/whisper/layer.py:1-40, src/whisper/attn.py:1-80, src/whisper/out.py:1-80, src/hunyuan/attn.py:1-80, src/whisper/attn.py:80-130.
